# Will this change to a Trainium2 kernel pass its check?

The kernel runs 3 model parts in a row (pythia1b, helium, granmoe) on the 8 cores of one Trainium2 chip. It is written with Tile and Bass and kept as a source tree under src/, which a build step joins into one file. The check builds it, runs it in the instruction-level simulator with the race detector on, and compares the outputs with a reference. The source before the change passes.

## The change

~~~diff
--- a/src/common/kit.py
+++ b/src/common/kit.py
@@ -12,7 +12,7 @@
         self.banks = [Bank(b) for b in range(8)]
         self.section, self.seen = None, {}
         self.stream = Stream(self)
-        self.small = {name: Count(self, "small_" + name, step=16) for name in ("gains", "trig", "rest")}
+        self.small = {name: Count(self, "small_" + name, step=16) for name in ("gains", "trig", "biases", "rest")}
         self.loaded, self.ports = {}, {}
     def all_counts(self):
         return [*self.counts.values(), *self.stream.slots, *self.small.values()]
--- a/src/common/vectors.py
+++ b/src/common/vectors.py
@@ -13,13 +13,13 @@
     for n, name in enumerate(("cos", "sin")):
         k.small["trig"].mark(k.act.dma_start(out=k.a["trig_raw"][:, :, n, :], in_=k.ins["pythia1b_" + name].rearrange("(n p) e -> p n e", p=P)))
 def load_rest(k):
-    count, raw = k.small["rest"], k.a["bias_raw"]
+    biases, count, raw = k.small["biases"], k.small["rest"], k.a["bias_raw"]
     for name, column in (("b_q", B_Q), ("b_k", B_K)):
         v = k.ins["pythia1b_" + name].rearrange("(t p) -> p t", p=P)
-        yield count.mark(k.sp.dma_start(out=raw[:, column : column + 2], in_=v, allow_slow_non_contiguous=True))
+        yield biases.mark(k.sp.dma_start(out=raw[:, column : column + 2], in_=v, allow_slow_non_contiguous=True))
     for name, column, width in (("b_v", B_V, 2), ("b_up", B_UP, 8), ("b_o", B_O, 2), ("b_down", B_DOWN, 2)):
         v = k.ins["pythia1b_" + name].rearrange("(p j) -> p j", p=P)
-        yield count.mark(k.sp.dma_start(out=raw[:, column : column + width], in_=v))
+        yield biases.mark(k.sp.dma_start(out=raw[:, column : column + width], in_=v))
     for n, name in enumerate(("cos", "sin")):
         yield count.mark(k.sp.dma_start(out=k.a["g_trig"][:, n, :], in_=k.ins["granmoe_" + name].broadcast_to([P, 32])))
     rank = k.sp.partition_id()
@@ -44,7 +44,7 @@
     k.release(3, k.gains_made)
 def widen_biases(k):
     raw, wide = k.a["bias_raw"], k.a["bias"]
-    k.hold(k.pool, k.small["rest"].now())
+    k.hold(k.pool, k.small["biases"].now())
     k.settle("pool", k.pool.tensor_copy(wide[:, :B_OUT], raw[:, :B_OUT]))
     total = k.pool.tensor_tensor(wide[:, B_OUT:], wide[:, B_O:B_DOWN], wide[:, B_DOWN:B_OUT], ALU.add)
     k.biases_made = k.done("pool", total)
--- /dev/null
+++ b/src/common/warm.py
@@ -0,0 +1,5 @@
+from src.common.shapes import P
+def warm(k, count, bank=0):
+    for _ in range(count):
+        k.pe.matmul(k.a.f32(bank, P, P), k.a["ident"], k.a["ones"], start=True, stop=True)
+
--- a/src/granmoe/body.py
+++ b/src/granmoe/body.py
@@ -1,19 +1,25 @@
 from src.common.exchange import sent
 from src.common.fold import rows_from_tiles
+from src.common.warm import warm
 from src.granmoe import attend, finish, project
 from src.helium import finish as h_finish
+IDLE = 6
 def decode(k):
     k.act.preload_act_table_set("natural_log_exp_and_others")
     squared = project.inputs(k, 0)
+    warm(k, 7, IDLE)
     project.root(k, 1, squared)
     project.keep(k, 2, project.products(k, 2))
-    scored = attend.scores(k, 3)
-    powers = attend.softmax(k, 3, scored)
+    warm(k, 11, IDLE)
+    powers = attend.softmax(k, 3, attend.scores(k, 3))
     k.hold(k.dve, sent(k, "part_a"))
+    warm(k, 10, IDLE)
     folded = [h_finish.fold(k, 0, 4)]
     attend.sums(k, (1, 2), powers)
-    k.part_z = attend.output(k, 0, attend.mix(k, 7))
+    mixed = attend.mix(k, 7)
+    warm(k, 6, IDLE)
+    k.part_z = attend.output(k, 0, mixed)
     folded.append(h_finish.fold(k, 1, 5))
-    k.piece_h = rows_from_tiles(k, "own_h", "piece_h", 6, "dve", *folded)
+    k.piece_h = rows_from_tiles(k, "own_h", "piece_h", IDLE, "dve", *folded)
     finish.residual(k, 4)
 
--- a/src/pythia1b/prompt.py
+++ b/src/pythia1b/prompt.py
@@ -1,11 +1,8 @@
 from src.common import vectors
-from src.common.shapes import P
+from src.common.warm import warm
 from src.granmoe import prepare
 from src.pythia1b import attend, mlp, norm, project, rope, spread
 UP_BANKS = (6, 7, 0, 2, 3, 4, 7, 0)
-def warm(k, count, bank=0):
-    for _ in range(count):
-        k.pe.matmul(k.a.f32(bank, P, P), k.a["ident"], k.a["ones"], start=True, stop=True)
 def front(k):
     k.h_a_ready, k.h_m_ready, k.hid_ready, k.turned = [None] * 16, [None] * 16, {}, []
     vectors.widen_biases(k)
@@ -13,7 +10,7 @@
     warm(k, 44)
     norm.emit(k)
     vectors.spread_gains(k)
-    warm(k, 20)
+    warm(k, 52)
 def projections(k):
     filled = {}
     for n in spread.ROW_ORDER:
~~~

## Review

The diff splits the count small_rest into small_biases and small_rest, and adds PE matmuls into bank 6 inside the granmoe decode. Which lines in src wait on, mark or otherwise use the small counts, the bias_raw tile, load_rest and the warm function?

~~~text
$ grep -rnE 'small\b|small\[|bias_raw|load_rest|widen_biases|biases_made|warm\(|\"ones\"|\"ident\"|all_counts|g_trig' src
src/schedule.py:44:    small = vectors.load_rest(k)
src/schedule.py:47:        next(small, None)
src/schedule.py:48:    list(small)
src/common/kit.py:15:        self.small = {name: Count(self, "small_" + name, step=16) for name in ("gains", "trig", "rest")}
src/common/kit.py:17:    def all_counts(self):
src/common/kit.py:18:        return [*self.counts.values(), *self.stream.slots, *self.small.values()]
src/common/order.py:29:        for count in k.all_counts():
src/common/order.py:59:        for c in k.all_counts():
src/common/consts.py:9:    ("ident", "const", 1856, (P, P), BF16, "front", "final"),
src/common/consts.py:10:    ("ones", "const", 2112, (P, P), BF16, "front", "final"),
src/common/consts.py:20:    k.settle("pool", pool.memset(a["ident"], 0.0))
src/common/consts.py:21:    diagonal(k, a["ident"], 0, 1.0)
src/common/consts.py:24:    pool.memset(a["ones"], 1.0)
src/common/vectors.py:6:    count = k.small["gains"]
src/common/vectors.py:14:        k.small["trig"].mark(k.act.dma_start(out=k.a["trig_raw"][:, :, n, :], in_=k.ins["pythia1b_" + name].rearrange("(n p) e -> p n e", p=P)))
src/common/vectors.py:15:def load_rest(k):
src/common/vectors.py:16:    count, raw = k.small["rest"], k.a["bias_raw"]
src/common/vectors.py:24:        yield count.mark(k.sp.dma_start(out=k.a["g_trig"][:, n, :], in_=k.ins["granmoe_" + name].broadcast_to([P, 32])))
src/common/vectors.py:31:    k.hold(k.pe, k.small["gains"].now())
src/common/vectors.py:37:            last = k.pe.transpose(out[:, first : first + rows], source[:, j, :], k.a["ident"][:rows, :rows])
src/common/vectors.py:45:def widen_biases(k):
src/common/vectors.py:46:    raw, wide = k.a["bias_raw"], k.a["bias"]
src/common/vectors.py:47:    k.hold(k.pool, k.small["rest"].now())
src/common/vectors.py:50:    k.biases_made = k.done("pool", total)
src/common/fold.py:4:        last = k.pe.matmul(out, k.a["ident"], recv[:, r, :], start=False, stop=r == CORES - 1, skip_group_check=True)
src/common/fold.py:12:            last = k.pe.transpose(out[:, n, j, :], k.a[own][:, j, n * 96 : (n + 1) * 96], k.a["ident"])
src/pythia1b/spread.py:15:        last = k.pe.transpose(out[:, d % 2, n * P : (n + 1) * P], x[:, d // LANES, d % LANES, :], k.a["ident"])
src/pythia1b/project.py:26:    k.hold(k.act, k.q_filled, k.biases_made)
src/pythia1b/project.py:27:    k.hold(k.dve, k.k_filled, k.biases_made)
src/pythia1b/rope.py:6:    k.hold(k.pe, k.small["trig"].now())
src/pythia1b/rope.py:12:                last = k.pe.transpose(cols, k.a["trig_raw"][:, n, which, :], k.a["ident"])
src/pythia1b/plan.py:39:    ("bias_raw", "const", 864, (P, 20), BF16, "front", "final"),
src/pythia1b/prompt.py:6:def warm(k, count, bank=0):
src/pythia1b/prompt.py:8:        k.pe.matmul(k.a.f32(bank, P, P), k.a["ident"], k.a["ones"], start=True, stop=True)
src/pythia1b/prompt.py:11:    vectors.widen_biases(k)
src/pythia1b/prompt.py:13:    warm(k, 44)
src/pythia1b/prompt.py:16:    warm(k, 20)
src/pythia1b/finish.py:8:    k.hold(k.pe, k.small["rest"].now())
src/pythia1b/finish.py:14:            last = k.pe.matmul(tokens, x, k.a["ident"][:96, :96], start=j == n == 0, stop=j == n == 1, skip_group_check=True)
src/pythia1b/attend.py:13:    return k.done("pe", k.pe.matmul(out[:, n * P : keys], k.a["ident"], k.a["causal"], start=False, stop=True))
(53 lines in all)
~~~

The hits show small_rest held at vectors.py:47 on pool and at pythia1b/finish.py:8 on PE, but the output stopped at 40 of 53 lines. What does kit.py around the count's creation say about banks, hold, settle and the reset list, which the first hunk touches?

~~~text
$ cat -n src/common/kit.py | sed -n '1,75p'
1	from concourse import mybir
2	from src.common.order import ENGINES, Bank, Count, Section, hold
3	from src.common.stream import Stream
4	ALU = mybir.AluOpType
5	ACT = mybir.ActivationFunctionType
6	class Kit:
7	    def __init__(self, tc, arena, ins, outs):
8	        self.tc, self.nc, self.a, self.ins, self.outs = tc, tc.nc, arena, ins, outs
9	        self.pe, self.act, self.dve = tc.nc.tensor, tc.nc.scalar, tc.nc.vector
10	        self.pool, self.sp = tc.nc.gpsimd, tc.nc.sync
11	        self.counts = {name: Count(self, "count_" + name) for name in ENGINES}
12	        self.banks = [Bank(b) for b in range(8)]
13	        self.section, self.seen = None, {}
14	        self.stream = Stream(self)
15	        self.small = {name: Count(self, "small_" + name, step=16) for name in ("gains", "trig", "rest")}
16	        self.loaded, self.ports = {}, {}
17	    def all_counts(self):
18	        return [*self.counts.values(), *self.stream.slots, *self.small.values()]
19	    def open(self, name, ends=("pe", "act", "dve")):
20	        return Section(self, name, ends)
21	    def hold(self, engine, *marks):
22	        hold(self, engine, marks)
23	    def done(self, engine, inst):
24	        return self.counts[engine].mark(inst)
25	    def settle(self, engine, inst):
26	        mark = self.done(engine, inst)
27	        self.hold(getattr(self, engine), mark)
28	        return mark
29	    def now(self, engine):
30	        return self.counts[engine].now()
31	    def bank(self, number):
32	        self.hold(self.pe, *self.banks[number].free)
33	        self.banks[number].free = ()
34	    def release(self, number, *marks):
35	        self.banks[number].free += marks
~~~

kit.py:31-35 answers it: bank() holds PE on the marks that release() stored, and then clears them; warm calls neither. From the diff's IDLE = 6 the open question is who else uses bank 6: which lines in src/helium take, release or address PSUM banks?

~~~text
$ grep -rnE '\.bank\(|\.release\(|a\.f32\(|a\.b16\(|a\.bf16\(|banks\b|BANK' src/helium
src/helium/down.py:7:        k.bank(bank)
src/helium/down.py:8:    out = k.a.f32(bank, P, HALF)
src/helium/down.py:17:    out = k.a.f32(bank, P, HALF)
src/helium/down.py:22:    k.release(bank, kept)
src/helium/body.py:14:        banks = (2 * (f % 2), 2 * (f % 2) + 1)
src/helium/body.py:15:        gated, upped = gate_up.product(k, "w_gate", f, banks[0]), gate_up.product(k, "h_up", f, banks[1])
src/helium/body.py:19:        gate_up.join(k, f, banks, gated, upped)
src/helium/norm.py:17:    k.bank(bank)
src/helium/norm.py:18:    out = k.a.f32(bank, P, HALF)
src/helium/norm.py:24:    k.release(bank, k.root_ready)
src/helium/finish.py:5:    k.bank(bank)
src/helium/finish.py:7:    out = k.a.f32(bank, P, HALF)
src/helium/finish.py:11:    k.release(bank, mark)
src/helium/gate_up.py:13:    k.bank(bank)
src/helium/gate_up.py:14:    out = k.a.f32(bank, rows, HALF)
src/helium/gate_up.py:20:def join(k, f, banks, gated, upped):
src/helium/gate_up.py:24:    scaled = k.done("dve", k.dve.tensor_tensor(tmp[:, 0, :], k.a.f32(banks[0], rows, HALF), root, ALU.mult))
src/helium/gate_up.py:25:    k.release(banks[0], scaled)
src/helium/gate_up.py:29:    scaled = k.done("dve", k.dve.tensor_tensor(tmp[:, 1, :], k.a.f32(banks[1], rows, HALF), root, ALU.mult))
src/helium/gate_up.py:30:    k.release(banks[1], scaled)
~~~

The diff's decode calls h_finish.fold and project functions, and kit.py:31-35 showed that bank() makes PE wait for the marks stored by release(). In the schedule, which section precedes granmoe, and how is load_rest stepped through at schedule.py:44-48?

~~~text
$ cat -n src/schedule.py | sed -n '1,80p'
1	from src.common import consts, exchange, store, vectors
2	from src.common.exchange import arrival
3	from src.common.fold import rows_from_tiles
4	from src.granmoe import body as g_body
5	from src.granmoe import finish as g_finish
6	from src.granmoe import load as g_load
7	from src.granmoe import prepare, project
8	from src.helium import body as h_body
9	from src.helium import load as h_load
10	from src.pythia1b import finish, load, prompt, second
11	def run(k):
12	    with k.open("constants", ends=("pool",)):
13	        consts.emit(k)
14	        prepare.constants(k)
15	    with k.open("stack") as section:
16	        layer_one(k)
17	        layer_two(k)
18	        layer_three(k)
19	        section.finish("w_o w_down", k.down_a_done)
20	        section.finish("x w_v w_q w_k h_a h_m", k.up_done)
21	        section.finish("w_gate", k.gate_up_done)
22	        store.rows_landed(k, section, "rows_b", "rows_b", exchange.sent(k, "part_h1"))
23	        section.finish("rows_a", k.piece_a[1])
24	    store.prompt_rows(k, 1, "rows_b")
25	    with k.open("rows") as section:
26	        store.rows_landed(k, section, "rows_a", "rows_a")
27	    store.prompt_rows(k, 0, "rows_a")
28	    with k.open("final"):
29	        g_finish.fold(k, 1)
30	        exchange.all_sent(k)
31	    store.decoded(k)
32	    for n in range(2):
33	        with k.open(f"last{n}") as section:
34	            store.rows_landed(k, section, f"rows_h{n}", f"rows_h{n}")
35	        store.helium_rows(k, n)
36	def layer_one(k):
37	    x = load.prompt(k)
38	    k.stream.load(k.act, *x[1])
39	    k.stream.feed([x[0], x[2]])
40	    vectors.load_gains(k)
41	    projections = load.projections(k)
42	    k.stream.feed(projections[:1], k.loaded["x0"])
43	    k.stream.feed(projections[1:2], k.loaded["x1"])
44	    small = vectors.load_rest(k)
45	    for big in projections[2:] + load.up(k):
46	        k.stream.feed([big])
47	        next(small, None)
48	    list(small)
49	    k.stream.feed(load.out(k) + g_load.projections(k) + g_load.past(k, "k_past", "k_past"))
50	    prompt.front(k)
51	    prompt.projections(k)
52	    up = h_load.up_low(k) + h_load.up_high(k)
53	    k.stream.feed(h_load.gate(k) + up[:1], k.k_filled)
54	    prompt.attention_and_up(k)
55	    k.hold(k.pool, k.softmax_done)
56	    project.clear(k)
57	    prompt.down_second_half(k)
58	    exchange.scatter_parts(k, "part_b", "send_b", "recv_b", *k.parts_b)
59	    second.turn_keys(k)
60	    exchange.signal(k, "turned", k.keys_read)
61	    k.stream.feed(up[1:2], arrival(k, "part_b"), exchange.sent(k, "part_b"))
62	    prepare.repeat_keys(k)
63	    k.folded_b = finish.fold(k, 1, "b", 4)
64	    exchange.gather(k, "y", exchange.flat(k.a["own_b"]), k.a["recv_y"], k.folded_b, arrival(k, "turned"))
65	    second.up_first_half(k)
66	    k.stream.feed(up[2:] + h_load.down(k), arrival(k, "y"), exchange.sent(k, "y"), k.up_done)
67	    second.down_first_half(k)
68	    exchange.scatter_parts(k, "part_a", "send_a", "recv_a", *k.parts_a)
69	    k.stream.feed(g_load.past(k, "v_past", "v_stage") + g_load.output(k), arrival(k, "part_a"), exchange.sent(k, "part_a"))
70	def layer_two(k):
71	    h_body.gate_and_up(k)
72	    exchange.to_root(k, [exchange.rows_job(k, "rows_b", "piece_b", "rows_b", k.piece_b[1], arrival(k, "part_a"))])
73	    exchange.signal(k, "gated", k.gate_up_done)
74	    h_body.down_first(k)
75	    exchange.gather(k, "x", k.a["send_x"], k.a["recv_x"], k.shared, k.parts_cleared)
76	    h_body.down_lane(k, 0)
77	    exchange.scatter_lane(k, "part_h0", "send_h", 0, "recv_h0", *k.parts_h, arrival(k, "gated"))
78	    k.values_made = [prepare.sort_values(k, engine, lane) for engine, lane in (("dve", 0), ("dve", 1), ("act", 2))]
79	    h_body.down_lane(k, 1)
80	    k.values_made.append(prepare.sort_values(k, "act", 3))
~~~

Every bank() hit in src/helium takes a number from its caller, and down.py:7 does so at a deeper indentation; schedule.py:48 drains load_rest before prompt.front at line 50. The open hazard from the first hunk is a reader that relied on the pool's wait for small_rest. What else does load_rest mark on it after the trig rows?

~~~text
$ cat -n src/common/vectors.py | sed -n '1,60p'
1	from concourse import bass
2	from src.common.kit import ALU
3	from src.common.shapes import OWN, P
4	from src.pythia1b.plan import B_DOWN, B_K, B_O, B_OUT, B_Q, B_UP, B_V
5	def load_gains(k):
6	    count = k.small["gains"]
7	    for n, name in enumerate(("g_a", "b_a", "g_m", "b_m")):
8	        v = k.ins["pythia1b_" + name].rearrange("(r c) -> r c", c=1024)
9	        count.mark(k.act.dma_start(out=k.a["rows_ln"][2 * n : 2 * n + 2, :], in_=v))
10	    for row, name in ((0, "helium_g_m"), (8, "granmoe_g_a")):
11	        v = k.ins[name].rearrange("(r c) -> r c", c=OWN)
12	        count.mark(k.act.dma_start(out=k.a["rows_rms"][row : row + v.shape[0], :], in_=v))
13	    for n, name in enumerate(("cos", "sin")):
14	        k.small["trig"].mark(k.act.dma_start(out=k.a["trig_raw"][:, :, n, :], in_=k.ins["pythia1b_" + name].rearrange("(n p) e -> p n e", p=P)))
15	def load_rest(k):
16	    count, raw = k.small["rest"], k.a["bias_raw"]
17	    for name, column in (("b_q", B_Q), ("b_k", B_K)):
18	        v = k.ins["pythia1b_" + name].rearrange("(t p) -> p t", p=P)
19	        yield count.mark(k.sp.dma_start(out=raw[:, column : column + 2], in_=v, allow_slow_non_contiguous=True))
20	    for name, column, width in (("b_v", B_V, 2), ("b_up", B_UP, 8), ("b_o", B_O, 2), ("b_down", B_DOWN, 2)):
21	        v = k.ins["pythia1b_" + name].rearrange("(p j) -> p j", p=P)
22	        yield count.mark(k.sp.dma_start(out=raw[:, column : column + width], in_=v))
23	    for n, name in enumerate(("cos", "sin")):
24	        yield count.mark(k.sp.dma_start(out=k.a["g_trig"][:, n, :], in_=k.ins["granmoe_" + name].broadcast_to([P, 32])))
25	    rank = k.sp.partition_id()
26	    k.is_root = rank < 1
27	    own = k.ins["pythia1b_x"][:, bass.ds(rank * OWN, OWN)].rearrange("(n p) d -> p n d", p=96)
28	    yield count.mark(k.sp.dma_start(out=k.a["x_own"], in_=own))
29	def spread_gains(k):
30	    k.bank(3)
31	    k.hold(k.pe, k.small["gains"].now())
32	    out, column = k.a.bf16(3, P, 88), 0
33	    for name, rows, lanes in (("rows_ln", 8, 8), ("rows_rms", 12, 2)):
34	        source = k.a[name].rearrange("r (q j) -> r j q", j=lanes)
35	        for j in range(lanes):
36	            first = column + rows * j
37	            last = k.pe.transpose(out[:, first : first + rows], source[:, j, :], k.a["ident"][:rows, :rows])
38	        column += rows * lanes
39	    k.hold(k.act, k.done("pe", last))
40	    for first, width, lanes in ((0, 64, 8), (64, 24, 2)):
41	        sorted_in = k.a["gains"][:, first : first + width].rearrange("p (r j) -> p j r", j=lanes)
42	        last = k.act.copy(sorted_in, out[:, first : first + width].rearrange("p (j r) -> p j r", j=lanes))
43	    k.gains_made = k.done("act", last)
44	    k.release(3, k.gains_made)
45	def widen_biases(k):
46	    raw, wide = k.a["bias_raw"], k.a["bias"]
47	    k.hold(k.pool, k.small["rest"].now())
48	    k.settle("pool", k.pool.tensor_copy(wide[:, :B_OUT], raw[:, :B_OUT]))
49	    total = k.pool.tensor_tensor(wide[:, B_OUT:], wide[:, B_O:B_DOWN], wide[:, B_DOWN:B_OUT], ALU.add)
50	    k.biases_made = k.done("pool", total)
~~~

schedule.py:71-79 puts h_body.down_first and h_body.down_lane ahead of further layer-two work, and the diff's decode warms bank 6 without bank(). Which bank numbers do the two lanes of the helium body use?

~~~text
$ cat -n src/helium/body.py | sed -n '1,60p'
1	from src.common.exchange import arrival, sent
2	from src.common.fold import rows_from_tiles
3	from src.granmoe import prepare
4	from src.helium import down, gate_up, norm
5	from src.pythia1b import finish
6	def gate_and_up(k):
7	    k.joined, k.squared = [None] * 7, [None, None]
8	    k.hold(k.act, arrival(k, "y"), sent(k, "part_b"))
9	    k.h_in_ready += [norm.scale_input(k, d) for d in range(len(k.h_in_ready), 16)]
10	    for half in range(2):
11	        norm.squares(k, half)
12	    k.act.preload_act_table_set("natural_log_exp_and_others")
13	    for f in range(7):
14	        banks = (2 * (f % 2), 2 * (f % 2) + 1)
15	        gated, upped = gate_up.product(k, "w_gate", f, banks[0]), gate_up.product(k, "h_up", f, banks[1])
16	        if f == 0:
17	            norm.root(k, 3)
18	            k.act.preload_act_table_set("silu_and_others")
19	        gate_up.join(k, f, banks, gated, upped)
20	        if f == 1:
21	            k.piece_b = rows_from_tiles(k, "own_b", "piece_b", 6, "dve", k.folded_b)
22	            prepare.clear_new_value(k)
23	    k.gate_up_done = k.now("pe")
24	def down_first(k):
25	    prepare.clear_parts(k)
26	    k.hold(k.act, sent(k, "part_b"))
27	    for d in (0, 1):
28	        down.product(k, d, 4 + d, range(6))
29	    for d in range(8):
30	        down.keep_part(k, d, 4 + d % 4, down.product(k, d, 4 + d % 4, range(6, 7) if d < 2 else range(7)), "act")
31	    k.folded_a = finish.fold(k, 0, "a", 3)
32	def down_lane(k, lane):
33	    k.hold(k.dve, sent(k, "part_b"))
34	    for n, d in enumerate(range(8 + lane, 16, 2)):
35	        down.keep_part(k, d, 4 + n % 4, down.product(k, d, 4 + n % 4, range(7)), "dve" if n % 2 else "act")
36	    k.parts_h = (k.now("act"), k.now("dve"))
~~~

The grep hits at helium/down.py:7-22 show a bank taken at line 7, addressed again at line 17 and released at line 22 with a mark named kept. Which engine makes that mark, and when is the bank of a lane read out?

~~~text
$ cat -n src/helium/down.py | sed -n '1,40p'
1	from src.common.shapes import HALF, P
2	from src.helium.config import HID_TILES, tile_rows
3	FIRST = 168
4	def product(k, d, bank, hidden):
5	    i, j = divmod(d, 2)
6	    if hidden[0] == 0:
7	        k.bank(bank)
8	    out = k.a.f32(bank, P, HALF)
9	    for f in hidden:
10	        k.hold(k.pe, k.loaded[f"h_down{f // 3}"], k.joined[f])
11	        rows = tile_rows(f)
12	        cols = k.a["h_down"][:rows, f, :].rearrange("p (i q j) -> p i j q", i=8, j=2)[:, i, j, :]
13	        last = k.pe.matmul(out, cols, k.a["h_hid"][:rows, f, :], start=f == 0, stop=f == HID_TILES - 1)
14	    return k.done("pe", last)
15	def keep_part(k, d, bank, filled, name):
16	    engine, copy = (k.dve, k.dve.tensor_copy) if name == "dve" else (k.act, k.act.copy)
17	    out = k.a.f32(bank, P, HALF)
18	    k.hold(engine, filled)
19	    if d < 8:
20	        k.shared = k.done(name, copy(k.a["send_x"][:, 24 * d : 24 * d + 24], out[:, FIRST:]))
21	    kept = k.done(name, copy(k.a["send_h"][:, d, :], out))
22	    k.release(bank, kept)
23	    return kept
~~~

body.py:34-35 and down.py:16-22 answer it: lane 1 visits d = 9, 11, 13, 15 with banks 4 + n, so d = 13 fills bank 6 and n = 2 picks ACT as its reader. Schedule.py:78 gives ACT sort_values lane 2 before that. What follows line 80 before decode?

~~~text
$ cat -n src/schedule.py | sed -n '80,110p'
80	    k.values_made.append(prepare.sort_values(k, "act", 3))
81	    exchange.scatter_lane(k, "part_h1", "send_h", 1, "recv_h1", *k.parts_h)
82	    k.piece_a = rows_from_tiles(k, "own_a", "piece_a", 3, "act", k.folded_a)
83	    exchange.to_root(k, [exchange.rows_job(k, "rows_a", "piece_a", "rows_a", k.piece_a[1])])
84	def layer_three(k):
85	    g_body.decode(k)
86	    z = ("z", [(lambda rank: k.a["recv_z"][:, rank, :], k.a["g_part"])], (k.part_z,))
87	    rows = [exchange.half_rows_job(k, f"rows_h{n}", "piece_h", n, f"rows_h{n}", k.piece_h[n]) for n in range(2)]
88	    exchange.to_root(k, [z, *rows])
~~~

schedule.py:82-85: after lane 1, rows_from_tiles on bank 3 with ACT named comes before decode. From the diff, warm(k, 7, IDLE) stands after project.inputs and before project.root. Which PE waits does project.inputs make, and do they reach past the ACT mark of d = 13?

~~~text
$ cat -n src/granmoe/project.py | sed -n '1,70p'
1	from src.common.exchange import arrival
2	from src.common.kit import ALU
3	from src.common.norms import inverse_root
4	from src.common.shapes import CORES, P
5	from src.granmoe.config import PAIRS, PAST, SEQS, TILES, WIDTH
6	def by_group(ap):
7	    return ap.rearrange("p g (r a) -> p r a g", a=2)
8	def clear(k):
9	    k.pool.memset(k.a["g_x"], 0.0)
10	    k.cleared = k.settle("pool", k.pool.memset(k.a["g_mix"], 0.0))
11	def inputs(k, bank):
12	    k.bank(bank)
13	    out = k.a.f32(bank, P, TILES * SEQS)
14	    tiles = k.a["recv_y"].rearrange("p i (j t) -> p i j t", j=2)[:, 0:4, :, 168:192]
15	    k.pe.matmul(out.rearrange("p (i j t) -> p i j t", i=4, j=2), k.a["ident"], tiles, start=True, stop=False)
16	    k.hold(k.pe, arrival(k, "x"))
17	    for r in range(CORES):
18	        last = k.pe.matmul(out, k.a["ident"], k.a["recv_x"][:, r, :], start=False, stop=r == CORES - 1)
19	    x = k.a["g_x"][:, :, :SEQS]
20	    k.hold(k.dve, k.done("pe", last), k.cleared)
21	    k.x_ready = k.done("dve", k.dve.tensor_copy(x, out.rearrange("p (d t) -> p d t", t=SEQS)))
22	    k.release(bank, k.x_ready)
23	    k.hold(k.dve, k.x_ready)
24	    return k.done("dve", k.dve.tensor_tensor(k.a["g_sq"], x, x, ALU.mult))
25	def root(k, bank, squared):
26	    k.bank(bank)
27	    k.hold(k.pe, squared)
28	    out = k.a.f32(bank, P, SEQS)
29	    for d in range(TILES):
30	        last = k.pe.matmul(out, k.a["ones"], k.a["g_sq"][:, d, :], start=d == 0, stop=d == TILES - 1)
31	    k.hold(k.act, k.done("pe", last))
32	    rooted = inverse_root(k, k.a["g_root"], out, WIDTH, k.a["eps"])
33	    k.release(bank, rooted)
34	    k.hold(k.dve, rooted)
35	    root = k.a["g_root"].rearrange("p (r a) -> p r a", a=2).unsqueeze(3).broadcast_to([P, PAIRS, 2, 2])
36	    k.settle("dve", k.dve.tensor_tensor(k.a["g_mask"], k.a["parity"], root, ALU.mult))
37	def products(k, bank):
38	    k.bank(bank)
39	    k.hold(k.pe, k.x_ready)
40	    out = k.a.f32(bank, P, 4, SEQS)
41	    for slot, w in enumerate((k.a["f_q"][:, :, 0, :], k.a["f_q"][:, :, 1, :], k.a["f_k"], k.a["f_v"])):
42	        for d in range(TILES):
43	            last = k.pe.matmul(out[:, slot, :], w[:, d, :], k.a["g_x"][:, d, :SEQS], start=d == 0, stop=d == TILES - 1)
44	    return k.done("pe", last)
45	def keep(k, bank, projected):
46	    out, mask = k.a.f32(bank, P, 4, SEQS), k.a["g_mask"]
47	    k.hold(k.dve, projected)
48	    k.q_ready = k.done("dve", k.dve.tensor_tensor(k.a["g_q"], by_group(out[:, 0:2, :]), mask, ALU.mult))
49	    k.hold(k.dve, k.keys_repeated)
50	    key = out[:, 2, :].rearrange("p (r a) -> p r a", a=2)
51	    k.settle("dve", k.dve.tensor_tensor(k.a["g_ktmp"], key, mask[:, :, :, 0], ALU.mult))
52	    k.key_ready = k.done("dve", k.dve.tensor_tensor(k.a["keys_t"][:, :, PAST], k.a["g_ktmp"][:, :, 0], k.a["g_ktmp"][:, :, 1], ALU.add))
53	    k.release(bank, k.done("dve", k.dve.tensor_tensor(k.a["g_v"], out[:, 3, :], k.a["g_root"], ALU.mult)))
~~~

project.py:11-24 answers it: PE takes bank 0, then waits for arrival x at line 16; the wait on squared stands in root at line 27, behind the first warm. Open besides: vectors.py:24 and 28 leave g_trig and x_own on small_rest. Who reads those two tiles, and who still waits for that count?

~~~text
$ grep -rnE 'g_trig|x_own|small\["|biases_made|folded_a|trig_made|def (hold|arrival|sort_values|rows_from_tiles)\b' src
src/schedule.py:82:    k.piece_a = rows_from_tiles(k, "own_a", "piece_a", 3, "act", k.folded_a)
src/common/kit.py:21:    def hold(self, engine, *marks):
src/common/order.py:63:def hold(k, engine, marks):
src/common/vectors.py:6:    count = k.small["gains"]
src/common/vectors.py:14:        k.small["trig"].mark(k.act.dma_start(out=k.a["trig_raw"][:, :, n, :], in_=k.ins["pythia1b_" + name].rearrange("(n p) e -> p n e", p=P)))
src/common/vectors.py:16:    count, raw = k.small["rest"], k.a["bias_raw"]
src/common/vectors.py:24:        yield count.mark(k.sp.dma_start(out=k.a["g_trig"][:, n, :], in_=k.ins["granmoe_" + name].broadcast_to([P, 32])))
src/common/vectors.py:28:    yield count.mark(k.sp.dma_start(out=k.a["x_own"], in_=own))
src/common/vectors.py:31:    k.hold(k.pe, k.small["gains"].now())
src/common/vectors.py:47:    k.hold(k.pool, k.small["rest"].now())
src/common/vectors.py:50:    k.biases_made = k.done("pool", total)
src/common/fold.py:6:def rows_from_tiles(k, own, piece, bank, engine, *ready):
src/common/exchange.py:42:def arrival(k, name):
src/pythia1b/project.py:26:    k.hold(k.act, k.q_filled, k.biases_made)
src/pythia1b/project.py:27:    k.hold(k.dve, k.k_filled, k.biases_made)
src/pythia1b/rope.py:6:    k.hold(k.pe, k.small["trig"].now())
src/pythia1b/plan.py:33:    ("x_own", "act", 66176, (96, 4, OWN), BF16, "front", "gate_up"),
src/pythia1b/finish.py:8:    k.hold(k.pe, k.small["rest"].now())
src/pythia1b/finish.py:12:            x = k.a["x_own"][:, 2 * half + n, :].rearrange("p (q j) -> p j q", j=2)[:, j, :]
src/granmoe/plan.py:19:    ("g_trig", "const", 3264, (P, 2, 32), BF16, "front", "final"),
src/granmoe/prepare.py:39:def sort_values(k, engine, lane):
src/granmoe/prepare.py:48:        trig = k.a["g_trig"][:, n, :].unsqueeze(1).unsqueeze(1).broadcast_to([P, TILES, 2, 32])
src/granmoe/prepare.py:61:    k.hold(k.dve, k.gains_made, k.small["rest"].now(), k.loaded["g_wq"], k.loaded["g_wk"], k.loaded["g_wv"])
src/helium/body.py:31:    k.folded_a = finish.fold(k, 0, "a", 3)
~~~

The grep answers it: finish.py:8 holds PE on small_rest ahead of the x_own line 12, and prepare.py:61 holds DVE on it; g_trig is read at prepare.py:48. Does line 61 stand ahead of that read on the same engine, and does sort_values at line 39 use PE or a bank?

~~~text
$ cat -n src/granmoe/prepare.py | sed -n '25,85p'
25	    k.keys_read = k.done("pe", last)
26	    return k.keys_read
27	def keep_keys(k, group, bank, transposed):
28	    k.hold(k.dve, transposed)
29	    pairs = k.a["keys_t"][:, group * GROUP : (group + 1) * GROUP, :PAST]
30	    k.keys_made = k.done("dve", k.dve.tensor_copy(pairs, k.a.bf16(bank, P, GROUP, PAST)))
31	    k.release(bank, k.keys_made)
32	def repeat_keys(k):
33	    k.hold(k.pool, k.keys_made)
34	    k.keys_repeated = k.done("pool", k.pool.tensor_copy(k.a["keys_t"][:, :, PAST:], k.a["keys_t"][:, :, : COLUMNS - PAST]))
35	def clear_parts(k):
36	    k.parts_cleared = k.done("dve", k.dve.memset(k.a["recv_z"], 0.0))
37	def clear_new_value(k):
38	    k.value_cleared = k.settle("dve", k.dve.memset(k.a["v_past"][64 : NEW + 1, LANES - 1, :], 0.0))
39	def sort_values(k, engine, lane):
40	    on, copy = (k.dve, k.dve.tensor_copy) if engine == "dve" else (k.act, k.act.copy)
41	    k.hold(on, k.loaded["v_stage"], k.value_cleared)
42	    source = k.a["v_stage"].rearrange("p b (l e) -> p l b e", l=LANES)[:, lane]
43	    return k.done(engine, copy(k.a["v_past"][:ROWS, lane].rearrange("p (b e) -> p b e", b=SEQS), source))
44	def _turned(k, w, out):
45	    by_cos, by_sin = (k.a["f_tmp"][:, n, :].rearrange("p (d h e) -> p d h e", d=TILES, h=2) for n in range(2))
46	    k.hold(k.dve, k.now("dve"))
47	    for n, product in enumerate((by_cos, by_sin)):
48	        trig = k.a["g_trig"][:, n, :].unsqueeze(1).unsqueeze(1).broadcast_to([P, TILES, 2, 32])
49	        yield k.done("dve", k.dve.tensor_tensor(product, w.rearrange("p d (h e) -> p d h e", h=2), trig, ALU.mult))
50	    c, s = by_cos, by_sin
51	    k.hold(k.dve, k.now("dve"))
52	    yield k.done("dve", k.dve.tensor_tensor(c[:, :, 0, :], c[:, :, 0, :], s[:, :, 1, :], ALU.subtract))
53	    yield k.done("dve", k.dve.tensor_tensor(c[:, :, 1, :], c[:, :, 1, :], s[:, :, 0, :], ALU.add))
54	    k.hold(k.dve, k.now("dve"))
55	    yield from _gained(k, k.a["f_tmp"][:, 0, :].rearrange("p (d m) -> p d m", d=TILES), out)
56	def _gained(k, w, out):
57	    gain = k.a["gains"][:, GAIN_G : GAIN_G + TILES].unsqueeze(2).broadcast_to([P, TILES, HEAD])
58	    for copy in range(2):
59	        yield k.done("dve", k.dve.tensor_tensor(out[:, :, copy * HEAD : (copy + 1) * HEAD], w, gain, ALU.mult))
60	def fold_weights(k):
61	    k.hold(k.dve, k.gains_made, k.small["rest"].now(), k.loaded["g_wq"], k.loaded["g_wk"], k.loaded["g_wv"])
62	    for g in range(2):
63	        yield from _turned(k, k.a["g_wq"][:, :, g * HEAD : (g + 1) * HEAD], k.a["f_q"][:, :, g, :])
64	    yield from _turned(k, k.a["g_wk"], k.a["f_k"])
65	    yield from _gained(k, k.a["g_wv"], k.a["f_v"])
~~~

prepare.py:61 holds DVE before _turned reads g_trig on DVE at lines 63-64, so that hazard closes; sort_values at 39-43 names DVE or ACT and no bank. Following schedule.py:82, does rows_from_tiles give PE a wait on an ACT mark later than d = 13's copy?

~~~text
$ cat -n src/common/fold.py | sed -n '1,30p'
1	from src.common.shapes import CORES, P
2	def add_parts(k, out, recv):
3	    for r in range(CORES):
4	        last = k.pe.matmul(out, k.a["ident"], recv[:, r, :], start=False, stop=r == CORES - 1, skip_group_check=True)
5	    return k.done("pe", last)
6	def rows_from_tiles(k, own, piece, bank, engine, *ready):
7	    k.bank(bank)
8	    k.hold(k.pe, *ready)
9	    out = k.a.bf16(bank, 96, 2, 2, P)
10	    for n in range(2):
11	        for j in range(2):
12	            last = k.pe.transpose(out[:, n, j, :], k.a[own][:, j, n * 96 : (n + 1) * 96], k.a["ident"])
13	    on, copy = (k.dve, k.dve.tensor_copy) if engine == "dve" else (k.act, k.act.copy)
14	    k.hold(on, k.done("pe", last))
15	    copied = [k.done(engine, copy(k.a[piece][:, n, :].rearrange("p (q j) -> p j q", j=2), out[:, n, :, :])) for n in range(2)]
16	    k.release(bank, copied[1])
17	    return copied
~~~

fold.py:7-16 shows that rows_from_tiles holds PE on the bank's marks and on ready, and gives the ACT mark it makes to bank 3, so no wait on ACT's copy of d = 13 appears there. The exchange code and the body of Section were not read. Does the run report the unordered read and overwrite of bank 6?

## Verdict

1. The change gives the bias loads their own count, lengthens one warm run on bank 0, and adds warm matmuls into bank 6 in decode. 2. Split count: vectors.py:47 now waits for all six bias loads, since schedule.py:48 drains load_rest before line 50. The x_own read has its PE wait on small_rest at finish.py:8; the g_trig read at prepare.py:48 follows the DVE wait at line 61. That hazard is closed. 3. Bank 6: body.py:34-35 with lane 1 puts d = 13 in bank 4 + 2; n = 2 makes ACT the reader. down.py:18-22 reads the bank and stores ACT's mark as its free mark. Before, a user of bank 6 met that mark through bank() (kit.py:31-33), as rows_from_tiles does at fold.py:7. 4. warm writes bank 6 with no bank(). PE's path there is d = 15 in bank 7, rows_from_tiles on bank 3 with folded_a made before the lanes, then project.inputs on bank 0 with arrival x (project.py:12-18). Those lines name no ACT mark after d = 13's copy; the wait on squared (project.py:27) comes later and is a DVE mark. ACT also has sort_values lane 2 ahead of that copy (schedule.py:78). 5. Open: exchange code, norm.emit before the 52 warm matmuls, later decode banks. The unread code is unlikely to order PE behind ACT. 6. The heaviest risk fires: PE overwrites bank 6 unordered with ACT's read, likely reported as a data race.

Forecast: data race.

## The check

~~~text
tile_stack_pythia1b_helium_granmoe.py: 42 modules, 1444 lines
E   concourse.bass_interp.WorkerRaceCondition: Worker process crashed during simulation: 1 (exit code 1), 2 (exit code 1), 3 (exit code 1), 4 (exit code 1), 5 (exit code 1), 6 (exit code 1), 8 (exit code 1)
E   Worker 1 raised bass_rust.PsumBankConflict: PSUM bank conflict (core 0): PE WRITE(bank6) and the earlier Activation READ(bank6) both use PSUM bank 6, partitions 0-31, and nothing orders them: the earlier instruction is Activation instruction #110 and engine PE is only synchronized with Activation instructions through #107. Two engines may not access one 2048-byte PSUM bank within the same 32-partition quadrant at the same time, reads included and whether or not their bytes overlap (here partitions 0-127 on Activation and 0-127 on PE): the bank is one single-ported RAM per partition and the hardware does not arbitrate. On trn2 the NEFF runs to completion and NRT reports TRAINIUM_NC_ERROR_TYPE_PSUM_COLLISION (NRT_EXEC_COMPLETED_WITH_ERR, code 1004), a colliding read can return corrupted data and a colliding Activation or DVE write is mostly dropped; measured for every pairing of a PE write, an Activation read or write and a DVE read or write in one block, clean across quadrants and across banks. Order the two with a semaphore wait, or put them on different banks. (neuron-cc's sched
E   Prior Instruction I-3094 : ACT TensorCopy wait:S[count_pe]>=126 out=[dt.bfloat16@timed_kernel/send_h_2925_set+2496:[[3072, 128], [1, 192]]] in=[dt.float32@bank6_set:[[512, 128], [1, 192]]]  update:S[count_act]++1 layer=timed_kernel
E   Current Instruction I-3826 :  PE Matmult out=[dt.float32@bank6_set:[[512, 128], [1, 128]]] in=[dt.bfloat16@timed_kernel/ones_107_set:[[128, 128], [1, 128]], dt.bfloat16@timed_kernel/ident_97_set:[[128, 128], [1, 128]]] start_tensor_calc=True stop_tensor_calc=True tile_size=(128, 128) tile_position=(0, 0)  layer=timed_kernel
E   Prior READ AP: PhysicalAccessPattern(ap=[[512, 128], [1, 192]], offset=0, dtype=dt.float32, dynamic_ap_info=None, memref='bank6', memsetref='bank6_set', shape_register=None, bass_ap=None)
E   Current WRITE AP: PhysicalAccessPattern(ap=[[512, 128], [1, 128]], offset=0, dtype=dt.float32, dynamic_ap_info=None, memref='bank6', memsetref='bank6_set', shape_register=None, bass_ap=None)
E   Prior Instruction Traceback:
E     File "test_sim_stack_pythia1b_helium_granmoe.py", line 1161, in test_tile_stack_pythia1b_helium_granmoe
E       _rtest()
E     File "test_sim_stack_pythia1b_helium_granmoe.py", line 867, in test_tile_stack_pythia1b_helium_granmoe
E       _ret = tile_stack_pythia1b_helium_granmoe_kernel(tc, ins, outs)
E     File "src/main.py:23, in tile_stack_pythia1b_helium_granmoe_kernel
E       schedule__run(k)
E     File "src/schedule.py:17, in schedule__run
E       schedule__layer_two(k)
E     File "src/schedule.py:79, in schedule__layer_two
E       helium_body__down_lane(k, 1)
E     File "src/helium/body.py:35, in helium_body__down_lane
E       helium_down__keep_part(k, d, 4 + n % 4, helium_down__product(k, d, 4 + n % 4, range(7)), "dve" if n % 2 else "act")
E     File "src/helium/down.py:21, in helium_down__keep_part
E       kept = k.done(name, copy(k.a["send_h"][:, d, :], out))
E   Current Instruction Traceback:
E     File "test_sim_stack_pythia1b_helium_granmoe.py", line 1161, in test_tile_stack_pythia1b_helium_granmoe
E       _rtest()
E     File "test_sim_stack_pythia1b_helium_granmoe.py", line 867, in test_tile_stack_pythia1b_helium_granmoe
E       _ret = tile_stack_pythia1b_helium_granmoe_kernel(tc, ins, outs)
E     File "src/main.py:23, in tile_stack_pythia1b_helium_granmoe_kernel
E       schedule__run(k)
E     File "src/schedule.py:18, in schedule__run
E       schedule__layer_three(k)
E     File "src/schedule.py:85, in schedule__layer_three
E       granmoe_body__decode(k)
E     File "src/granmoe/body.py:10, in granmoe_body__decode
E       common_warm__warm(k, 7, granmoe_body__IDLE)
E     File "src/common/warm.py:4, in common_warm__warm
E       k.pe.matmul(k.a.f32(bank, common_shapes__P, common_shapes__P), k.a["ident"], k.a["ones"], start=True, stop=True)
E   (The other workers' errors are in this exception's `raised`, and on stderr.)
1 failed
~~~

## Finding the cause

The run reports the unordered read and overwrite: PE's warm from body.py:10 writes bank 6 over ACT's copy of down.py:21, emitted at schedule.py:79, with ACT known only through #107 and not #110. Do the later users of banks in granmoe attend touch bank 6 between the other warms?

~~~text
$ cat -n src/granmoe/attend.py | sed -n '1,75p'
1	from concourse import bass_isa, mybir
2	from src.common.kit import ACT, ALU
3	from src.common.shapes import P
4	from src.granmoe.config import LANES, NEW, PADDED, PAIRS, ROWS, SCORE_SCALE, SEQS
5	def rows_of(lane):
6	    return ROWS if lane < LANES - 1 else NEW + 1
7	def scores(k, bank):
8	    k.bank(bank)
9	    k.hold(k.pe, k.q_ready)
10	    out = k.a.f32(bank, P, LANES, 48)
11	    for lane in range(LANES):
12	        if lane == LANES - 1:
13	            k.hold(k.pe, k.key_ready)
14	        for pair in range(PAIRS):
15	            q = k.a["g_q"][:, pair, :, :].rearrange("p a g -> p (a g)")
16	            keys = k.a["keys_t"][:, pair, ROWS * lane : ROWS * lane + P]
17	            last = k.pe.matmul(out[:, lane, 4 * pair : 4 * pair + 4], keys, q, start=True, stop=True)
18	    return k.done("pe", last)
19	def softmax(k, bank, scored):
20	    out, top, diff = k.a.f32(bank, P, LANES, 48), k.a["g_top"], k.a["g_diff"]
21	    k.hold(k.dve, scored)
22	    over_lanes = k.dve.tensor_reduce(top[:, 0, :], out.rearrange("p l n -> p n l"), axis=mybir.AxisListType.X, op=ALU.max)
23	    k.hold(k.pool, k.done("dve", over_lanes))
24	    k.hold(k.dve, k.done("pool", k.pool.partition_all_reduce(top[:, 1, :], top[:, 0, :], P, bass_isa.ReduceOp.max)))
25	    every = top[:, 1, :].unsqueeze(1).broadcast_to([P, LANES, 48])
26	    subtracted = k.done("dve", k.dve.tensor_tensor(diff, out, every, ALU.subtract))
27	    k.release(bank, subtracted)
28	    k.hold(k.act, subtracted)
29	    return k.done("act", k.act.activation(k.a["g_p"], diff, ACT.Exp, scale=SCORE_SCALE))
30	def sums(k, banks, powers):
31	    for bank in banks:
32	        k.bank(bank)
33	    k.hold(k.pe, powers)
34	    p, total, new = k.a["g_p"], k.a.f32(banks[0], P, 48), k.a.f32(banks[1], P, 48)
35	    for lane in range(LANES):
36	        rows = rows_of(lane)
37	        last = k.pe.matmul(total, k.a["ones"][:rows, :], p[:rows, lane, :], start=lane == 0, stop=lane == LANES - 1)
38	    summed = k.done("pe", last)
39	    weighed = k.done("pe", k.pe.matmul(new, k.a["pick_new"], p[: NEW + 1, LANES - 1, :], start=True, stop=True))
40	    tmp = k.a["g_tmp"]
41	    k.hold(k.dve, summed)
42	    k.settle("dve", k.dve.reciprocal(tmp[:, 0, :], total))
43	    k.dve.tensor_tensor(tmp[:, 0, :], tmp[:, 0, :], k.a["parity"].rearrange("p r a g -> p (r a g)"), ALU.mult)
44	    k.hold(k.dve, weighed)
45	    v = k.a["g_v"].unsqueeze(2).broadcast_to([P, SEQS, 2])
46	    both = k.dve.tensor_tensor(tmp[:, 1, :].rearrange("p (t g) -> p t g", g=2), new.rearrange("p (t g) -> p t g", g=2), v, ALU.mult)
47	    ready = k.done("dve", both)
48	    for bank in banks:
49	        k.release(bank, ready)
50	def mix(k, bank):
51	    k.bank(bank)
52	    k.hold(k.pe, *k.values_made)
53	    out, p = k.a.f32(bank, P, 48), k.a["g_p"]
54	    for pair in range(PAIRS):
55	        for lane in range(LANES):
56	            rows = rows_of(lane)
57	            v, weights = k.a["v_past"][:rows, lane, P * pair : P * (pair + 1)], p[:rows, lane, 4 * pair : 4 * pair + 4]
58	            last = k.pe.matmul(out[:, 4 * pair : 4 * pair + 4], v, weights, start=lane == 0, stop=lane == LANES - 1)
59	    tmp = k.a["g_tmp"]
60	    k.hold(k.dve, k.done("pe", last), k.now("dve"))
61	    added = k.settle("dve", k.dve.tensor_tensor(tmp[:, 2, :], tmp[:, 1, :], out, ALU.add))
62	    k.release(bank, added)
63	    mixed = k.a["g_mix"][:, :PAIRS].rearrange("p r a g -> p (r a g)")
64	    return k.done("dve", k.dve.tensor_tensor(mixed, tmp[:, 2, :], tmp[:, 0, :], ALU.mult))
65	def output(k, bank, mixed):
66	    k.bank(bank)
67	    k.hold(k.pe, mixed, *k.stream.marks("g_wo"))
68	    out = k.a.f32(bank, P, 256)
69	    for i in range(4):
70	        for g in range(2):
71	            weights = k.a["g_mix"][:, :, :, g].rearrange("p r a -> p (r a)")
72	            rows, w = out[PADDED * i : PADDED * (i + 1), :], k.a["g_wo"][:, g, 256 * i : 256 * i + 256]
73	            last = k.pe.matmul(rows, weights, w, start=g == 0, stop=g == 1)
74	    k.hold(k.act, k.done("pe", last))
75	    kept = k.done("act", k.act.copy(k.a["g_part"], out))
~~~

kit.py:31-35 passes the bank's stored marks to hold in common/order.py, and the diff's warm never does so. How does order.py define the free marks of a Bank and drop waits already seen?

~~~text
$ cat -n src/common/order.py | sed -n '1,80p'
1	from typing import NamedTuple
2	ENGINES = ("pe", "act", "dve", "pool", "sp")
3	class Mark(NamedTuple):
4	    sem: object
5	    value: int
6	    section: str | None
7	class Count:
8	    def __init__(self, k, name, step=1):
9	        self.k, self.sem, self.step, self.value = k, k.tc.alloc_semaphore(name), step, 0
10	    def mark(self, inst):
11	        inst.then_inc(self.sem, self.step)
12	        self.value += self.step
13	        return self.now()
14	    def now(self):
15	        return Mark(self.sem, self.value, self.k.section.name)
16	class Bank:
17	    def __init__(self, number):
18	        self.number, self.free = number, ()
19	class Section:
20	    def __init__(self, k, name, ends):
21	        self.k, self.name, self.ends, self.finished = k, name, ends, {}
22	    def finish(self, names, *marks):
23	        for name in names.split():
24	            self.finished[name] = marks
25	    def __enter__(self):
26	        k = self.k
27	        assert k.section is None
28	        k.section, k.seen = self, {}
29	        for count in k.all_counts():
30	            count.value = 0
31	        for bank in k.banks:
32	            bank.free = ()
33	        k.a.touched.clear()
34	        k.loaded.clear()
35	        self.done = {}
36	        k.tc.no_sync_barrier()
37	        self.critical = k.tc.tile_critical(name=self.name, done=self.done)
38	        self.critical.__enter__()
39	        return self
40	    def __exit__(self, kind, value, trace):
41	        k = self.k
42	        if kind is None:
43	            self.list_done()
44	        k.section = None
45	        stop = self.critical.__exit__(kind, value, trace)
46	        if kind is None:
47	            k.tc.no_sync_barrier()
48	        return stop
49	    def list_done(self):
50	        k = self.k
51	        ends = [k.counts[name].now() for name in self.ends if k.counts[name].value]
52	        lists = {(m.sem, m.value): [] for marks in self.finished.values() for m in marks}
53	        free = {f"bank{b.number}": b.free for b in k.banks}
54	        for name in sorted(k.a.touched):
55	            marks = self.finished.get(name) or free.get(name) or ends
56	            for mark in marks:
57	                assert mark.section == self.name, f"{name}: finished at a mark of section {mark.section}"
58	                lists.setdefault((mark.sem, mark.value), []).append(k.a.whole(name))
59	        for c in k.all_counts():
60	            if c.value:
61	                lists.setdefault((c.sem, c.value), [])
62	        self.done.update(lists)
63	def hold(k, engine, marks):
64	    for mark in marks:
65	        if mark is None:
66	            continue
67	        assert mark.section in (None, k.section.name), f"a mark of section {mark.section} is waited for in {k.section.name}"
68	        key = (id(engine), id(mark.sem))
69	        if k.seen.get(key, 0) < mark.value:
70	            engine.wait_ge(mark.sem, mark.value)
71	            k.seen[key] = mark.value
~~~

attend.py lines 7-75 take their banks from the caller, and body.py passes 3, 1, 2, 7 and 0, so none of those lines reads bank 6; order.py:63-71 emits a wait where the mark's value exceeds the one recorded in k.seen for that engine and semaphore. Does check.log name another kind of error for the other workers?

~~~text
$ grep -rnE 'PsumBankConflict|RaceCondition|SemaphoreRace|raised|engine PE is only|Error' check.log
422:E   concourse.bass_interp.WorkerRaceCondition: Worker process crashed during simulation: 1 (exit code 1), 2 (exit code 1), 3 (exit code 1), 4 (exit code 1), 5 (exit code 1), 6 (exit code 1), 8 (exit code 1)
423:E   Worker 1 raised bass_rust.PsumBankConflict: PSUM bank conflict (core 0): PE WRITE(bank6) and the earlier Activation READ(bank6) both use PSUM bank 6, partitions 0-31, and nothing orders them: the earlier instruction is Activation instruction #110 and engine PE is only synchronized with Activation instructions t
463:E   (The other workers' errors are in this exception's `raised`, and on stderr.)
~~~

check.log does not settle it: seven workers are listed as crashed, but only Worker 1's error is printed, a PsumBankConflict over bank 6; the other workers' errors are not in the hits. Does one bank(IDLE) ahead of the first warm in decode order PE behind ACT's copy and let the check pass?

The message names PE's matmul into bank 6 (common/warm.py:4, called at granmoe/body.py:10) and ACT's earlier copy out of bank 6 (helium/down.py:21, from down_lane(k, 1) at schedule.py:79). In lane 1, n = 2 gives d = 13, bank 4 + 2 and ACT as reader (body.py:34-35 in helium). down.py:22 stores ACT's mark as bank 6's free mark, and kit.py:31-33 makes PE wait for it through bank(). The added warm(k, 7, IDLE) skips bank(), and PE arrives knowing ACT through #107 while the copy is #110. The first user to call bank(6) again is rows_from_tiles at the end of decode, after the warm matmuls. The added line warm(k, 7, IDLE) in the diff's decode set it off.

~~~diff
--- a/src/granmoe/body.py
+++ b/src/granmoe/body.py
@@ -7,6 +7,7 @@
 def decode(k):
     k.act.preload_act_table_set("natural_log_exp_and_others")
     squared = project.inputs(k, 0)
+    k.bank(IDLE)
     warm(k, 7, IDLE)
     project.root(k, 1, squared)
     project.keep(k, 2, project.products(k, 2))
~~~

The check likely passes: PE waits once for ACT's copy of d = 13 before the first warm matmul, the later warms follow on PE, and the printed attend lines put no reader on bank 6 before rows_from_tiles. A new deadlock is unlikely, as ACT's copy waits for earlier PE work.

~~~text
tile_stack_pythia1b_helium_granmoe.py: 42 modules, 1445 lines
Relative error of output 0 in the simulator: 4.123e-03
Relative error of output 1 in the simulator: 4.886e-03
Relative error of output 2 in the simulator: 4.886e-03
1 passed
~~~

## Why

In helium/body.py, down_lane(k, 1) fills PSUM bank 6 with d = 13, and ACT copies it out at helium/down.py:21; down.py:22 stores ACT's mark as a free mark of bank 6. At kit.py:31-33, bank() has PE hold on such marks. The change's warm(k, 7, IDLE) in granmoe/body.py writes bank 6 without calling bank(). In the first run Worker 1 reported a PsumBankConflict between that matmul and ACT's copy: PE was synchronized with ACT through #107, and the copy was #110. With k.bank(IDLE) ahead of that warm as the sole addition, the check passed, the split count and all warm runs kept.

In these runs, PE's write to bank 6 failed while nothing ordered it after ACT's earlier read, and held where a PE wait for ACT's count, at that read's mark or later, came first.

Read before the verdict: src/common/kit.py:1-75, src/schedule.py:1-80, src/common/vectors.py:1-60, src/helium/body.py:1-60, src/helium/down.py:1-40, src/schedule.py:80-110, src/granmoe/project.py:1-70, src/granmoe/prepare.py:25-85, src/common/fold.py:1-30.
